# Will this change to a Trainium2 kernel pass its check?

The kernel runs 3 model parts in a row (stable3, qwenmoe, mobilellm) on the 8 cores of one Trainium2 chip. It is written with Tile and Bass and kept as a source tree under src/, which a build step joins into one file. The check builds it, runs it in the instruction-level simulator with the race detector on, and compares the outputs with a reference. The source before the change passes.

## The change

~~~diff
--- a/src/common/exchange.py
+++ b/src/common/exchange.py
@@ -23,8 +23,8 @@
         return self
     def broadcast(self, dst, src, **pattern):
         return self.cc.remote_dma_broadcast_einops(dst, src, remote_sem=self.came, **pattern)
-    def expect(self, count, hold=False):
-        self.cc.wait_inc(self.came, count, acquire=[t[:] for t in self.tensors], block_collective=hold)
+    def expect(self, count):
+        self.cc.wait_inc(self.came, count, acquire=[t[:] for t in self.tensors])
     def rows_to_owners(self, *blocks):
         n = 0
         for dst, src, a, b in blocks:
@@ -32,8 +32,8 @@
                 rows = slice(48 * half, 48 * half + 48)
                 n += self.broadcast(dst[rows, a:b], src[rows, a:b], rearrange="R (S t) n -> S (R t) n", sizes={"t": 6})
         self.expect(n)
-    def features_to_owners(self, dst, src, width, hold=False):
-        self.expect(self.broadcast(dst[:], src[0:48, 0:CORES * width], rearrange="R q (S n) -> S q R n", sizes={"n": width}), hold)
+    def features_to_owners(self, dst, src, width):
+        self.expect(self.broadcast(dst[:], src[0:48, 0:CORES * width], rearrange="R q (S n) -> S q R n", sizes={"n": width}))
     def sequences_to_owners(self, dst, src):
         self.expect(self.broadcast(dst[:].bitcast(F32), src[:].bitcast(F32), rearrange="R (S t) n -> S (R t) n", sizes={"t": 6}))
     def slots_to_all(self, dst, src, rows=None, row=None):
--- a/src/schedule.py
+++ b/src/schedule.py
@@ -37,9 +37,8 @@
     head.run(kit)
     x.at("h2").slots_to_all(mem["ht2"], mem["h2t"], mem["ss2_all"], mem["ss2_row"])
     qwenmoe.run(kit, "qw_down_b0")
-    x.at("y1 parts").features_to_owners(mem["gotf"], mem["part2"], MINE, hold=True)
+    x.at("y1 parts").features_to_owners(mem["gotf"], mem["part2"], MINE)
     stable3_rest.run(kit)
-    x.at("row parts").rows_to_owners((mem["got2"], mem["part2"], 0, 1152), (mem["got_o"], mem["part_o"], 0, 512))
 def third_layer(kit, mem, x):
     nc, outs = kit.nc, kit.outs
     project.run(kit, "mo_up")
@@ -47,6 +46,7 @@
     keys.run(kit)
     qwenmoe.rest(kit, (0,))
     attend.run(kit)
+    x.at("row parts").rows_to_owners((mem["got2"], mem["part2"], 0, 1152), (mem["got_o"], mem["part_o"], 0, 512))
     x.at("mix").slots_to_all(mem["mt_all"], mem["mt"])
     qwenmoe.rest(kit, (1, 2))
     outputs.rows(kit, "y1a", "got2", 0, 3, 384, 1)
~~~

## Review

The diff drops the hold argument, which passed block_collective to wait_inc, and moves the "row parts" exchange from the second layer to after attend.run in third_layer. From the diff's hunk in src/schedule.py: which calls stand between the old and the new place, and which use got2, part2, got_o and part_o?

~~~text
$ cat -n src/schedule.py | sed -n '1,75p'
1	from concourse.engine_type import EngineType
2	from src.common import consts, outputs, vectors
3	from src.common.arena import Arena
4	from src.common.exchange import Exchange, mine_pieces, row_pieces
5	from src.common.kit import Kit
6	from src.common.lines import Line
7	from src.common.stream import Stream
8	from src.mobilellm import attend, finish, keys, mlp, out, project
9	from src.mobilellm import config as mobilellm_config
10	from src.mobilellm.config import MINE
11	from src.qwenmoe import config as qwenmoe_config
12	from src.qwenmoe import head
13	from src.qwenmoe import layer as qwenmoe
14	from src.stable3 import config as stable3_config
15	from src.stable3 import layer as stable3
16	from src.stable3 import rest as stable3_rest
17	def loads(ins):
18	    b = qwenmoe_config.loads_down(ins, "b", qwenmoe_config.B)
19	    return (stable3_config.loads(ins) + qwenmoe_config.loads_in(ins) + qwenmoe_config.loads_down(ins, "a", qwenmoe_config.A)
20	            + stable3_rest.loads(ins) + mobilellm_config.loads_project(ins) + mobilellm_config.loads_past(ins, "k") + b[:1]
21	            + mobilellm_config.loads_past(ins, "v") + b[1:3] + mobilellm_config.loads_out(ins) + b[3:] + mobilellm_config.loads_mlp(ins))
22	def run(tc, ins, outs):
23	    kit = Kit(tc, ins, outs)
24	    mem = kit.mem = Arena(kit.nc)
25	    kit.lines = {name: Line(tc, name) for name in ("xin", "tab", "vin", "small", "place", "pe", "act", "dve", "pool")}
26	    with mem.stack, tc.manual_schedule(engines={EngineType.Pool, EngineType.SP}), Exchange(kit) as x:
27	        kit.stream = Stream(kit, loads(ins))
28	        consts.embed(kit)
29	        first_layer(kit, mem, x)
30	        second_layer(kit, mem, x)
31	        third_layer(kit, mem, x)
32	def first_layer(kit, mem, x):
33	    stable3.run(kit, "qw_up31")
34	    x.at("y0 parts").rows_to_owners((mem["got1"], mem["part1"], 0, 2048))
35	def second_layer(kit, mem, x):
36	    vectors.spread(kit)
37	    head.run(kit)
38	    x.at("h2").slots_to_all(mem["ht2"], mem["h2t"], mem["ss2_all"], mem["ss2_row"])
39	    qwenmoe.run(kit, "qw_down_b0")
40	    x.at("y1 parts").features_to_owners(mem["gotf"], mem["part2"], MINE, hold=True)
41	    stable3_rest.run(kit)
42	    x.at("row parts").rows_to_owners((mem["got2"], mem["part2"], 0, 1152), (mem["got_o"], mem["part_o"], 0, 512))
43	def third_layer(kit, mem, x):
44	    nc, outs = kit.nc, kit.outs
45	    project.run(kit, "mo_up")
46	    x.at("qkv parts").sequences_to_owners(mem["gq"], mem["pq"])
47	    keys.run(kit)
48	    qwenmoe.rest(kit, (0,))
49	    attend.run(kit)
50	    x.at("mix").slots_to_all(mem["mt_all"], mem["mt"])
51	    qwenmoe.rest(kit, (1, 2))
52	    outputs.rows(kit, "y1a", "got2", 0, 3, 384, 1)
53	    outputs.rows(kit, "y0r", "got_o", 0, 1, 512, 7)
54	    out.run(kit, "mo_down")
55	    x.at("h4").mine_to_all(mem["h4a"], mem["h4b"], mem["pay"], mem["ss_row"], mem["ss_all"])
56	    qwenmoe.rest(kit, (3,))
57	    mlp.run(kit)
58	    x.at("rest parts").rows_to_owners((mem["got2"], mem["part2"], 1152, 2048))
59	    x.at("rows").to_rank0(row_pieces(mem["out0"], mem["y0"], 4, 512) + row_pieces(mem["out0"], mem["y0r"], 1, 512, 2048)
60	                          + row_pieces(mem["out1"], mem["y1a"], 3, 384))
61	    x.at("mlp parts").features_to_owners(mem["got4"], mem["part4"], MINE)
62	    nc.sync.dma_start(out=outs[0][:, :], in_=mem["out0"][:])
63	    nc.sync.dma_start(out=outs[1][:, 0:1152], in_=mem["out1"][:])
64	    outputs.rows(kit, "y1b", "got2", 1152, 2, 448, 6)
65	    x.at("rest rows").to_rank0(row_pieces(mem["out1b"], mem["y1b"], 2, 448))
66	    finish.run(kit)
67	    x.at("y2 rows").to_rank0(mine_pieces(mem["out2"], mem["y2"], MINE))
68	    nc.sync.dma_start(out=outs[1][:, 1152:], in_=mem["out1b"][:])
69	    nc.sync.dma_start(out=outs[2][:, :], in_=mem["out2"][:])
~~~

Lines 43-52 place project.run, the qkv parts exchange, keys.run, qwenmoe.rest(kit, (0,)) and attend.run between old and new place; outputs.rows reads got2 and got_o at lines 52-53. Following those tile names from the diff: where in src/ are part2, got2, part_o, got_o and gotf placed, written and read?

~~~text
$ grep -rnE 'part2|got2|part_o|got_o|gotf|"pq"|"gq"|mt_all|"mt"' src
src/qwenmoe/layer.py:23:        shown = down.store(kit, DOWN_A, A, done, mem["part2"])
src/qwenmoe/layer.py:25:        ends(sec, shown, *(mem[t] for t in ("ht2", "silu2", "tmp2", "hid2", "gates", "part2", "place", "y0", "gain2", "tab16",
src/qwenmoe/layer.py:36:            shown = down.store(kit, DOWN_B, B, done, mem["part2"])
src/qwenmoe/layer.py:37:            tensors.append(mem["part2"])
src/stable3/rest.py:21:        shown = deal(kit, [(freed, stream.count_of("st_rest"), mem["part_o"][:], ps)])
src/stable3/rest.py:23:        ends(sec, shown, mem["x_all"], mem["hid1"], mem["tab16"], mem["gain2"], mem["part_o"], mem.bank[0], mem.bank[BANK])
src/mobilellm/queries.py:10:    gq, qk, sel = mem["gq"], mem["qk"], kit.c16["fold6"][:48, 0:32]
src/mobilellm/project.py:12:            mm = nc.tensor.matmul(mem.bank[XT][:rows, 64 * i:64 * i + 48], lhsT=mem["gotf"][:, r, first:first + rows],
src/mobilellm/project.py:46:    pq = mem["pq"]
src/mobilellm/project.py:56:        ends(sec, shown, *(mem[t] for t in ("gotf", "xt", "xg", "sq3", "pq", "ga", "gain2", "tab16", "tab32")),
src/mobilellm/attend.py:25:    tiles = mem["mt"][:].rearrange("p (m k) b -> p m k b", m=3)
src/mobilellm/attend.py:40:        names = ("gq", "stat", "qk", "v_new", "qt", "turn", "sparse", "kt", "p", "pb", "pt", "dg", "pn", "mt", "gain2", "tab16", "tab32", "minus_half")
src/mobilellm/out.py:9:    mix = mem["mt_all"][:].rearrange("p r (k b) -> p k r b", b=SEQ)
src/mobilellm/out.py:34:        for name in ("mt_all", "xt", "x2", "pay", "sq4", "gm", "ss_row", "tab32"):
src/schedule.py:40:    x.at("y1 parts").features_to_owners(mem["gotf"], mem["part2"], MINE, hold=True)
src/schedule.py:42:    x.at("row parts").rows_to_owners((mem["got2"], mem["part2"], 0, 1152), (mem["got_o"], mem["part_o"], 0, 512))
src/schedule.py:46:    x.at("qkv parts").sequences_to_owners(mem["gq"], mem["pq"])
src/schedule.py:50:    x.at("mix").slots_to_all(mem["mt_all"], mem["mt"])
src/schedule.py:52:    outputs.rows(kit, "y1a", "got2", 0, 3, 384, 1)
src/schedule.py:53:    outputs.rows(kit, "y0r", "got_o", 0, 1, 512, 7)
src/schedule.py:58:    x.at("rest parts").rows_to_owners((mem["got2"], mem["part2"], 1152, 2048))
src/schedule.py:64:    outputs.rows(kit, "y1b", "got2", 1152, 2, 448, 6)
src/common/arena.py:9:    "hid2": ([128, 12, 96], BF16), "part2": ([96, 2048], BF16), "part_o": ([96, 512], BF16),
src/common/arena.py:10:    "got2": ([96, 2048], BF16), "got_o": ([96, 512], BF16), "y1a": ([96, 384], BF16), "y1b": ([64, 448], BF16), "y0r": ([32, 512], BF16),
src/common/arena.py:14:    "mt": ([128, 9, 6], BF16), "mt_all": ([128, 8, 54], BF16), "x2": ([128, 2, 48], F32), "sq4": ([128, 2, 48], F32), "pay": ([128, 2, 48], BF16),
src/common/arena.py:18:    "got1": ([96, 2048], BF16), "ht2": ([128, 8, 192], BF16), "gotf": ([48, 8, 144], BF16), "gq": ([48, 1922], BF16),
src/common/arena.py:24:        "kt": (0, [128, 18, 194], BF16), "sparse": (7008, [128, 18 * 134], BF16), "pq": (11840, [48, 1922], BF16), 
src/common/exchange.py:6:    "y0 parts": ("got1",), "h2": ("ht2", "ss2_all"), "y1 parts": ("gotf",), "qkv parts": ("gq",), "row parts": ("got2", "got_o"), "mix": ("mt_all",),
src/common/exchange.py:7:    "h4": ("h4a", "h4b", "ss_all"), "rest parts": ("got2",), "rows": ("out0", "out1"), "mlp parts": ("got4",), "rest rows": ("out1b",),
~~~

The grep lists part2 stored at src/qwenmoe/layer.py lines 23 and 36, the latter likely inside rest, and sent at schedule lines 40, 42 and 58. From that: which columns of part2 does qwenmoe.rest(kit, (0,)) write, now before the moved send of columns 0 to 1152?

~~~text
$ cat -n src/qwenmoe/layer.py | sed -n '1,45p'
1	from src.common.evacuate import ends
2	from src.common.lines import section
3	from src.common.warm import warm
4	from src.qwenmoe import down, experts, scale
5	from src.qwenmoe.config import A, B, DOWN_A, DOWN_B, EXPERTS
6	def run(kit, upto):
7	    nc, mem, lines = kit.nc, kit.mem, kit.lines
8	    with section(kit, "qwenmoe") as sec:
9	        for name in ("sparse", "kt"):
10	            sec.ends(lines["pool"], lines["pool"].inc(nc.gpsimd.memset(mem[name][:], 0.0)), mem[name])
11	        kit.stream.issue(upto)
12	        down.seed(kit, DOWN_A, A)
13	        ready = scale.roots(kit)
14	        read, hid = [lines["dve"].entry] * 2, [lines["dve"].entry]
15	        for e in range(EXPERTS):
16	            experts.matmuls(kit, e, [] if e < 2 else [(lines["dve"], read[e])])
17	            if e == 0:
18	                scaled = scale.spread(kit, ready)
19	            done, shown = experts.hidden(kit, e, scaled, read[e], hid[e])
20	            read.append(done)
21	            hid.append(shown)
22	        done = down.matmuls(kit, "a", DOWN_A, A, hid[1:])
23	        shown = down.store(kit, DOWN_A, A, done, mem["part2"])
24	        warm(kit, 7, 2)
25	        ends(sec, shown, *(mem[t] for t in ("ht2", "silu2", "tmp2", "hid2", "gates", "part2", "place", "y0", "gain2", "tab16",
26	                                          "tab32", "gs2", "ss2_all", "var2", "r2_own", "r2_cols", "minus_half")), *mem.bank)
27	def rest(kit, some):
28	    mem, freed = kit.mem, kit.lines["freed"]
29	    with section(kit, f"qw_rest{some[0]}") as sec:
30	        if 0 in some:
31	            down.seed(kit, DOWN_B, B)
32	        done = down.matmuls(kit, "b", DOWN_B, B, experts=some)
33	        tensors = [mem["hid2"], *(mem.bank[b] for b in DOWN_B)] + [mem["place"], mem["y0"]] * (0 in some)
34	        shown = [(freed, freed.total)]
35	        if 3 in some:
36	            shown = down.store(kit, DOWN_B, B, done, mem["part2"])
37	            tensors.append(mem["part2"])
38	        ends(sec, shown, *tensors)
~~~

The same grep points to src/common/exchange.py lines 6-7, where tiles are named per exchange. What does each exchange acquire and release, and what does expect do with hold?

~~~text
$ cat -n src/common/exchange.py | sed -n '1,75p'
1	import concourse.bass as bass
2	from concourse.engine_type import EngineType
3	from concourse.replica_groups import get_cc_xor_peer_info
4	from src.common.kit import CORES, F32
5	LANDINGS = {
6	    "y0 parts": ("got1",), "h2": ("ht2", "ss2_all"), "y1 parts": ("gotf",), "qkv parts": ("gq",), "row parts": ("got2", "got_o"), "mix": ("mt_all",),
7	    "h4": ("h4a", "h4b", "ss_all"), "rest parts": ("got2",), "rows": ("out0", "out1"), "mlp parts": ("got4",), "rest rows": ("out1b",),
8	    "y2 rows": ("out2",),
9	}
10	class Exchange:
11	    def __init__(self, kit):
12	        self.kit, self.mem = kit, kit.mem
13	        names = dict.fromkeys(t for ts in LANDINGS.values() for t in ts)
14	        self.opened = kit.tc.collective(replica_groups=[list(range(CORES))], shared_outs=[kit.mem[t][:] for t in names], sems=len(LANDINGS))
15	    def __enter__(self):
16	        self.cc = self.opened.__enter__()
17	        self.sem = dict(zip(LANDINGS, self.cc.sems))
18	        return self
19	    def __exit__(self, *what):
20	        return self.opened.__exit__(*what)
21	    def at(self, name):
22	        self.came, self.tensors = self.sem[name], [self.mem[t] for t in LANDINGS[name]]
23	        return self
24	    def broadcast(self, dst, src, **pattern):
25	        return self.cc.remote_dma_broadcast_einops(dst, src, remote_sem=self.came, **pattern)
26	    def expect(self, count, hold=False):
27	        self.cc.wait_inc(self.came, count, acquire=[t[:] for t in self.tensors], block_collective=hold)
28	    def rows_to_owners(self, *blocks):
29	        n = 0
30	        for dst, src, a, b in blocks:
31	            for half in range(2):
32	                rows = slice(48 * half, 48 * half + 48)
33	                n += self.broadcast(dst[rows, a:b], src[rows, a:b], rearrange="R (S t) n -> S (R t) n", sizes={"t": 6})
34	        self.expect(n)
35	    def features_to_owners(self, dst, src, width, hold=False):
36	        self.expect(self.broadcast(dst[:], src[0:48, 0:CORES * width], rearrange="R q (S n) -> S q R n", sizes={"n": width}), hold)
37	    def sequences_to_owners(self, dst, src):
38	        self.expect(self.broadcast(dst[:].bitcast(F32), src[:].bitcast(F32), rearrange="R (S t) n -> S (R t) n", sizes={"t": 6}))
39	    def slots_to_all(self, dst, src, rows=None, row=None):
40	        flat = src[:] if len(src.shape) == 2 else src[:].rearrange("p k t -> p (k t)")
41	        n = self.broadcast(dst[:], flat, repeat="R p f -> S p R f")
42	        if row is not None:
43	            n += self.broadcast(rows[:], row[:], repeat="R o f -> S (R o) f")
44	        self.expect(n)
45	    def mine_to_all(self, slots, stack, pay, row, rows):
46	        n = self.broadcast(slots[:], pay[:, 0, :], repeat="R p f -> S p R f")
47	        n += self.broadcast(stack[:], pay[:16, 1, :], repeat="R q f -> S (R q) f")
48	        n += self.broadcast(rows[:], row[:], repeat="R o f -> S (R o) f")
49	        self.expect(n)
50	    def to_rank0(self, pieces):
51	        for arm in self.kit.tc.SwitchCoreId([EngineType.Pool], n=128):
52	            rank = arm.logical % CORES
53	            peer = get_cc_xor_peer_info(arm.logical, rank, node_id_4=arm.node_id_4)
54	            to = {"rid": peer.peer_routing_id, "pnc": peer.peer_pid, "write_sem": self.came.sem}
55	            moves = [([bass.Src(src)], [bass.Dst(place(rank), **to)]) for place, src in pieces]
56	            engines = [e for e in range(16) if peer.peer_dma_mask >> e & 1]
57	            hands = [moves[i::len(engines)] for i in range(min(len(engines), len(moves)))]
58	            self.cc.remote_dma_fused([bass.RemoteDMATransfer(pieces=hand, dma_engine_mask=1 << e) for e, hand in zip(engines, hands)])
59	            if rank == 0:
60	                come = [get_cc_xor_peer_info(arm.logical + r, r, node_id_4=arm.node_id_4).peer_dma_mask for r in range(CORES)]
61	                self.expect(sum(min(bin(m).count("1"), len(moves)) for m in come))
62	def row_pieces(out, src, blocks, width, first=0):
63	    def place(half, n):
64	        return lambda r: out[48 * half + 6 * r:48 * half + 6 * r + 6, first + width * n:first + width * n + width]
65	    return [(place(half, n), src[32 * n + 6 * half:32 * n + 6 * half + 6, 0:width]) for n in range(blocks) for half in range(2)]
66	def mine_pieces(out, src, width):
67	    def place(n):
68	        return lambda r: out[6 * n:6 * n + 6, width * r:width * r + width]
69	    return [(place(n), src[6 * n:6 * n + 6, :]) for n in range(CORES)]
~~~

Layer lines 35-37 store part2 in rest when 3 is among the experts, so rest(kit, (0,)) does not; exchange lines 14-17 give each exchange its own semaphore, and line 27 acquires the landing tiles, with no release shown. From arena.py in the earlier grep: do part2, part_o, got2 and got_o share bytes with tiles that project, keys or attend fill?

~~~text
$ cat -n src/common/arena.py | sed -n '1,75p'
1	from contextlib import ExitStack
2	from src.common.consts import WIDTH
3	from src.common.kit import BF16, F32
4	FIXED = {
5	    "tab32": ([128, WIDTH], F32), "tab16": ([128, WIDTH], BF16), "place": ([128, 4, 96], BF16), "minus_half": ([128, 12], F32),
6	    "stat": ([128, 64], F32), "x_all": ([96, 2560], BF16), "vec_in": ([10, 512], BF16), "rows": ([4, 864], BF16), "gates_in": ([96, 3], BF16), "vec1f": ([128, 2, 20], F32),
7	    "hid1": ([128, 7, 96], BF16), "y0": ([128, 512], BF16), "gain2": ([128, 512], BF16), "gates": ([128, 4, 96], F32), "ss2_row": ([1, 12], F32),
8	    "ss2_all": ([8, 12], F32), "var2": ([8, 12], F32), "r2_own": ([8, 12], F32),
9	    "hid2": ([128, 12, 96], BF16), "part2": ([96, 2048], BF16), "part_o": ([96, 512], BF16),
10	    "got2": ([96, 2048], BF16), "got_o": ([96, 512], BF16), "y1a": ([96, 384], BF16), "y1b": ([64, 448], BF16), "y0r": ([32, 512], BF16),
11	    "xt": ([128, 2, 48], BF16), "xg": ([128, 2, 48], BF16), "sq3": ([128, 2, 48], F32), "ga": ([128, 2], F32), "turn": ([128, 128], BF16),
12	    "gm": ([128, 2], F32), "qk": ([128, 384], BF16), "v_new": ([32, 384], BF16), "qt": ([128, 3, 4, 6], BF16),
13	    "p": ([108, 193], F32), "pb": ([108, 193], BF16), "pt": ([96, 2, 108], BF16), "dg": ([108, 108], BF16), "pn": ([6, 108], BF16),
14	    "mt": ([128, 9, 6], BF16), "mt_all": ([128, 8, 54], BF16), "x2": ([128, 2, 48], F32), "sq4": ([128, 2, 48], F32), "pay": ([128, 2, 48], BF16),
15	    "ss_row": ([1, 48], F32), "ss_all": ([8, 48], F32), "h4a": ([128, 8, 48], BF16), "h4b": ([128, 48], BF16), "rdiag": ([48, 48], F32),
16	    "r4": ([128, 48], F32), "gate4": ([128, 144], F32), "up4": ([128, 144], F32), "silu4": ([128, 144], F32), "hid4": ([128, 3, 48], BF16),
17	    "part4": ([48, 1152], BF16), "got4": ([48, 8, 144], BF16), "y2": ([48, 144], BF16), "out2": ([48, 1152], BF16),
18	    "got1": ([96, 2048], BF16), "ht2": ([128, 8, 192], BF16), "gotf": ([48, 8, 144], BF16), "gq": ([48, 1922], BF16),
19	    "out0": ([96, 2560], BF16), "out1": ([96, 1152], BF16), "out1b": ([96, 896], BF16),
20	}
21	ZONES = {
22	    "low": {
23	        "z1": (0, [96, 2560], BF16), "ht1": (5120, [128, 20, 96], BF16), "silu1": (8960, [128, 672], F32), "part1": (11648, [96, 2048], BF16),
24	        "kt": (0, [128, 18, 194], BF16), "sparse": (7008, [128, 18 * 134], BF16), "pq": (11840, [48, 1922], BF16), 
25	    },
26	    "high": {
27	        "h2": (0, [128, 512], BF16), "h2t": (1024, [128, 16, 12], BF16), "turn_parts": (1408, [128, 2, 128], F32), "sq2": (2432, [128, 512], F32),
28	        "place32": (4480, [128, 4, 96], F32),
29	        "silu2": (0, [128, 2, 288], F32), "tmp2": (2304, [128, 288], F32),
30	        "gs2": (3456, [128, 288], F32), "r2_cols": (4608, [8, 96], F32),
31	    },
32	}
33	RING = 111 * 1024
34	def size_of(shape, dtype):
35	    n = 4 if dtype == F32 else 2
36	    for d in shape[1:]:
37	        n *= d
38	    return -(-n // 32) * 32
39	class Arena:
40	    def __init__(self, nc):
41	        self.nc, self.stack, self.t = nc, ExitStack(), {}
42	        self.start = -(-nc.sbuf_base // 32) * 32
43	        at = 0
44	        for name, (shape, dtype) in FIXED.items():
45	            self.put(name, shape, dtype, at)
46	            at += size_of(shape, dtype)
47	        for uses in ZONES.values():
48	            for name, (offset, shape, dtype) in uses.items():
49	                self.put(name, shape, dtype, at + offset)
50	            at += max(offset + size_of(shape, dtype) for offset, shape, dtype in uses.values())
51	        self.ring_at = at
52	        self.total = at + RING
53	        self.fence = self.stack.enter_context(nc.sbuf_tensor("arena", [128, self.total // 2], BF16))
54	        self.bank = [self.stack.enter_context(nc.psum_tensor(f"bank{i}", [128, 512], F32)) for i in range(8)]
55	    def put(self, name, shape, dtype, at):
56	        self.t[name] = self.nc.alloc_sbuf_tensor_at(name, shape, dtype, offset=self.start + at)
57	        return self.t[name]
58	    def __getitem__(self, name):
59	        return self.t[name]
~~~

Exchange line 27 shows that hold becomes block_collective of wait_inc, and those lines do not say what it does. In which files of lib/concourse are block_collective, wait_inc and remote_dma_broadcast_einops defined, and where is the flag used?

~~~text
$ grep -rnE 'block_collective|def wait_inc|def remote_dma_broadcast_einops|def remote_dma_fused' lib/concourse
(library or docs, not printed)
~~~

Arena lines 4-50 give part2, part_o, got2 and got_o consecutive fixed places, shared with no zone tile. The grep points to lib/concourse/tile.py lines 607, 655, 716, 734-806 and to an error text at open_sends.py line 656. What does tile.py require of executed waits when block_collective is not set?

~~~text
$ cat -n lib/concourse/tile.py | sed -n '730,808p'
(library or docs, not printed)
~~~

The same grep shows an error text at lib/concourse/open_sends.py line 656 that names a wait_inc with block_collective=True. Under which condition on open sends is that error raised?

~~~text
$ cat -n lib/concourse/open_sends.py | sed -n '595,672p'
(library or docs, not printed)
~~~

The refusal at open_sends.py concerns sends counted on a local_sem; exchange line 25 passes remote_sem alone. By the wait_inc docstring in tile.py, without block_collective the marker on one of the block's own semaphores executes nothing, while later accesses on the same core to the buffers in acquire= wait for the arrivals; the executed Pool wait ahead of this collective's later sends is gone. Open hazards: part2 overwritten under the moved send, gotf read early, got2/got_o read early, Pool order. Which columns do DOWN_A and DOWN_B store, and what uses Pool in src/?

~~~text
$ grep -rnE 'DOWN_A|DOWN_B|^[AB]\b|^A, B|def store|def section|def ends|def deal|gpsimd|lines\["pool"\]|with section|fence' src
src/qwenmoe/down.py:38:def store(kit, banks, cols, done, dst):
src/qwenmoe/config.py:13:A = [(0, 384), (384, 384), (768, 384)]
src/qwenmoe/config.py:14:B = [(1152, 448), (1600, 448)]
src/qwenmoe/config.py:15:DOWN_A, DOWN_B = (4, 5, 6), (5, 6)
src/qwenmoe/layer.py:5:from src.qwenmoe.config import A, B, DOWN_A, DOWN_B, EXPERTS
src/qwenmoe/layer.py:8:    with section(kit, "qwenmoe") as sec:
src/qwenmoe/layer.py:10:            sec.ends(lines["pool"], lines["pool"].inc(nc.gpsimd.memset(mem[name][:], 0.0)), mem[name])
src/qwenmoe/layer.py:12:        down.seed(kit, DOWN_A, A)
src/qwenmoe/layer.py:22:        done = down.matmuls(kit, "a", DOWN_A, A, hid[1:])
src/qwenmoe/layer.py:23:        shown = down.store(kit, DOWN_A, A, done, mem["part2"])
src/qwenmoe/layer.py:29:    with section(kit, f"qw_rest{some[0]}") as sec:
src/qwenmoe/layer.py:31:            down.seed(kit, DOWN_B, B)
src/qwenmoe/layer.py:32:        done = down.matmuls(kit, "b", DOWN_B, B, experts=some)
src/qwenmoe/layer.py:33:        tensors = [mem["hid2"], *(mem.bank[b] for b in DOWN_B)] + [mem["place"], mem["y0"]] * (0 in some)
src/qwenmoe/layer.py:36:            shown = down.store(kit, DOWN_B, B, done, mem["part2"])
src/qwenmoe/head.py:11:    with section(kit, "qw_head") as sec:
src/qwenmoe/scale.py:6:    mem, pool = kit.mem, kit.lines["pool"]
src/stable3/down.py:18:def store(kit, done):
src/stable3/norm.py:40:    kit.lines["pool"].wait(nc.vector, std)
src/stable3/layer.py:7:    with section(kit, "stable3") as sec:
src/stable3/layer.py:13:        pool = lines["pool"]
src/stable3/layer.py:14:        pool.wait(nc.gpsimd, pool.inc(nc.gpsimd.memset(mem["minus_half"][:], -0.5)))
src/stable3/layer.py:20:            sec.ends(pool, pool.inc(nc.gpsimd.memset(mem[name][:], 0.0)), mem[name])
src/stable3/rest.py:14:    with section(kit, "st_rest") as sec:
src/mobilellm/queries.py:48:    nc, mem, st, pool = kit.nc, kit.mem, kit.mem["stat"], kit.lines["pool"]
src/mobilellm/mlp.py:53:    with section(kit, "mo_mlp") as sec:
src/mobilellm/project.py:47:    with section(kit, "mo_project") as sec:
src/mobilellm/finish.py:6:    with section(kit, "mo_finish") as sec:
src/mobilellm/attend.py:33:    with section(kit, "mo_attend") as sec:
src/mobilellm/out.py:10:    with section(kit, "mo_out") as sec:
src/mobilellm/keys.py:7:    with section(kit, "mo_keys") as sec:
src/common/evacuate.py:1:def deal(kit, jobs, order="dve act"):
src/common/evacuate.py:11:def ends(sec, shown, *tensors):
src/common/outputs.py:6:    with section(kit, f"rows_{name}") as sec:
src/common/arena.py:53:        self.fence = self.stack.enter_context(nc.sbuf_tensor("arena", [128, self.total // 2], BF16))
src/common/lines.py:17:    def ends(self, line, count, *tensors):
src/common/lines.py:20:def section(kit, name):
src/common/stream.py:65:    def ends(self, sec):
src/common/rms.py:3:    nc, dve, pool = kit.nc, kit.lines["dve"], kit.lines["pool"]
src/common/rms.py:6:    dve.wait(nc.gpsimd, var)
(47 lines in all)
~~~

config lines 13-15 put DOWN_A stores at columns 0-1152 of part2 and DOWN_B at 1152-2048, so rest's later store lies outside the moved send. From lines.py lines 17-20 in that grep: what orders a send behind a section's stores to part_o and part2?

~~~text
$ cat -n src/common/lines.py | sed -n '1,70p'
1	from contextlib import contextmanager
2	class Line:
3	    def __init__(self, tc, name):
4	        self.sem = tc.alloc_semaphore(name)
5	        self.name = name
6	        self.total = 0
7	        self.entry = 0
8	    def inc(self, inst, n=1):
9	        inst.then_inc(self.sem, n)
10	        self.total += n
11	        return self.total
12	    def wait(self, engine, count):
13	        engine.wait_ge(self.sem, max(0, count - self.entry))
14	class Section:
15	    def __init__(self):
16	        self.done = {}
17	    def ends(self, line, count, *tensors):
18	        self.done.setdefault((line.sem, count - line.entry), []).extend(t[:] for t in tensors)
19	@contextmanager
20	def section(kit, name):
21	    for line in kit.lines.values():
22	        line.entry = line.total
23	    kit.stream.begin()
24	    sec = Section()
25	    with kit.tc.tile_critical(name=name, done=sec.done):
26	        yield sec
27	        kit.stream.ends(sec)
28	        for line in kit.lines.values():
29	            if line.total > line.entry:
30	                sec.done.setdefault((line.sem, line.total - line.entry), [])
~~~

lines.py lines 17-30 give Tile a done count for each named tile; stable3/rest.py lines 21-23 in the earlier grep name part_o. For the moved send of part_o: what in rest.py writes part_o, and where is it declared done?

~~~text
$ cat -n src/stable3/rest.py | sed -n '1,30p'
1	from src.common.evacuate import deal, ends
2	from src.common.lines import section
3	from src.common.products import along
4	from src.common.stream import Load
5	from src.common.warm import warm
6	from src.stable3.config import HID, MAIN
7	BANK = 3
8	def loads(ins):
9	    wd = ins["stable3_w_down"]
10	    src = wd[0:768, MAIN:].rearrange("(k p) n -> p k n", p=128)
11	    return [Load("st_rest", [128, 7, 512], lambda t: [(t[:, 0:6, :], src), (t[:96, 6, :], wd[768:864, MAIN:])])]
12	def run(kit):
13	    nc, mem, freed, stream = kit.nc, kit.mem, kit.lines["freed"], kit.stream
14	    with section(kit, "st_rest") as sec:
15	        w = stream.wait(nc.tensor, "st_rest")
16	        ps = mem.bank[BANK][:96, :]
17	        along(kit, [ps], kit.c16["eighth"][:96, 0:96], [mem["x_all"][:, MAIN:]], True, False)
18	        for i in range(7):
19	            mms = along(kit, [ps], mem["hid1"][:HID[i], i, :], [w[:HID[i], i, :]], False, i == 6)
20	        stream.free(mms[-1], "st_rest")
21	        shown = deal(kit, [(freed, stream.count_of("st_rest"), mem["part_o"][:], ps)])
22	        warm(kit, 0, 7)
23	        ends(sec, shown, mem["x_all"], mem["hid1"], mem["tab16"], mem["gain2"], mem["part_o"], mem.bank[0], mem.bank[BANK])
~~~

The earlier look at schedule.py showed outputs.rows reading got2 and got_o at lines 52-53, now after the moved send at its new place. In src/common/outputs.py: which instructions read these landing tiles, and does a section entry or a line wait hold them for the arrivals?

~~~text
$ cat -n src/common/outputs.py | sed -n '1,25p'
1	from src.common.evacuate import deal, ends
2	from src.common.lines import section
3	from src.common.products import fold
4	def rows(kit, name, got, first, blocks, width, bank):
5	    mem, pe = kit.mem, kit.lines["pe"]
6	    with section(kit, f"rows_{name}") as sec:
7	        ps = mem.bank[bank]
8	        mm = fold(kit, ps, kit.c16["fold12"][:96, :], [mem[got][:, first + width * n:first + width * n + width] for n in range(blocks)], width)
9	        shown = deal(kit, [(pe, pe.inc(mm), mem[name][:], ps[:32 * blocks, 0:width])])
10	        ends(sec, shown, mem[name], mem[got], mem["tab16"], ps)
~~~

The last lines show outputs.rows folding got2 and got_o as section tiles declared at line 10, so the arrival wait rests on Tile's acquire; rest.py line 21 stores part_o and line 23 names it done. No lines for attend, keys or project bodies were opened; what remains open is Tile's entry wait and Pool's work there. What does the check give?

## Verdict

1. The change makes the y1 parts wait a plain marker and moves the row parts exchange from behind stable3_rest.run to behind attend.run (schedule lines 40-50).
2. Hold: before, Pool waited for gotf before later sends; the wait_inc docstring (tile.py lines 739-746) says that later accesses on the same core to the buffers in acquire= wait for the arrivals, although a plain marker on one of the block's own semaphores executes nothing. gotf stays acquired (exchange lines 6, 27), and project line 12 reads it. The refusal in open_sends.py concerns local_sem sends; exchange line 25 passes remote_sem alone.
3. Source overwrite, weighing most: config lines 13-14 give A columns 0-1152 and B 1152-2048. The moved send reads 0-1152, and rest stores only with expert 3 (layer lines 35-37), at schedule line 56. That closes it; part_o is stored at rest.py line 21 and declared at line 23; arena lines 9-10 give it, got2 and got_o fixed places outside the zones.
4. Early read: outputs.rows reads got2 and got_o at schedule lines 52-53, still behind the moved expect; the section's entry wait is likely Tile's and was not read.
5. Counts: exchange line 17 gives one semaphore per exchange name, so row parts and rest parts do not mix.
6. Pool order: row parts now follows qkv parts and precedes mix; got2 and got_o are first read after it, so a cycle is unlikely. The bodies of attend, keys and project were not read; this stays open, weighed low.
7. Outcome: passes.

Forecast: passes.

## The check

~~~text
tile_stack_stable3_qwenmoe_mobilellm.py: 38 modules, 1343 lines
Relative error of output 0 in the simulator: 3.066e-03
Relative error of output 1 in the simulator: 4.715e-03
Relative error of output 2 in the simulator: 6.189e-03
1 passed
~~~

## What the pass rests on

The check passed, which does not show why. The moved arrivals likely rest most on the acquire list at src/common/exchange.py line 27 of the earlier source, since outputs.py line 8 has no explicit wait for got2. Does tile.py refuse a wait_inc lacking a landing tile, or a read of a shared_outs tile that was never acquired?

~~~text
$ grep -rnE 'acquire=|shared_outs|not acquired|without acquir|never acquired|needs? .*acquire' lib/concourse/tile.py
(library or docs, not printed)
~~~

Which lines of the changed src/common/exchange.py name LANDINGS, tensors and acquire, and does got2 appear in the table for another exchange?

~~~text
$ grep -rnE 'LANDINGS|tensors|acquire|got2|got_o' src/common/exchange.py
5:LANDINGS = {
6:    "y0 parts": ("got1",), "h2": ("ht2", "ss2_all"), "y1 parts": ("gotf",), "qkv parts": ("gq",), "row parts": ("got2", "got_o"), "mix": ("mt_all",),
7:    "h4": ("h4a", "h4b", "ss_all"), "rest parts": ("got2",), "rows": ("out0", "out1"), "mlp parts": ("got4",), "rest rows": ("out1b",),
13:        names = dict.fromkeys(t for ts in LANDINGS.values() for t in ts)
14:        self.opened = kit.tc.collective(replica_groups=[list(range(CORES))], shared_outs=[kit.mem[t][:] for t in names], sems=len(LANDINGS))
17:        self.sem = dict(zip(LANDINGS, self.cc.sems))
22:        self.came, self.tensors = self.sem[name], [self.mem[t] for t in LANDINGS[name]]
27:        self.cc.wait_inc(self.came, count, acquire=[t[:] for t in self.tensors])
~~~

Line 980 of tile.py asks for a declared shared_outs tensor, and those lines show no refusal of an unacquired read; exchange line 7 keeps got2 declared through rest parts. So taking got2 from line 6 likely builds. Where in lib/concourse do the uninitialized check and RaceCondition stand?

~~~text
$ grep -rnE 'uninitialized|potentially conflicting|RaceCondition' lib/concourse
(library or docs, not printed)
~~~

The y1a section at schedule line 52 of the earlier source follows attend.run and the mix exchange, and how soon it may start without got2's wait may depend in part on which banks attend holds. From the earlier grep, attend.py lines 33-40 declare its tiles, and y1a takes bank 1: which banks does attend list?

~~~text
$ cat -n src/mobilellm/attend.py | sed -n '1,45p'
1	from src.common.evacuate import deal, ends
2	from src.common.lines import section
3	from src.mobilellm import queries, softmax
4	from src.mobilellm.config import E, FLIP, MIX, PAIRS, PN, QK, ROT, SCORES, SEQ, SS, V
5	def mix(kit, shown):
6	    nc, mem, stream = kit.nc, kit.mem, kit.stream
7	    v = stream.wait(nc.tensor, "mo_v")
8	    shown[0][0].wait(nc.tensor, shown[0][1])
9	    ps = mem.bank[MIX]
10	    for i in range(PAIRS):
11	        for g in range(2):
12	            for s in range(2):
13	                nc.tensor.matmul(ps[64 * g:64 * g + 64, 3 * i:3 * i + 3], lhsT=v[:, 2 * i + g, E * s:E * s + E],
14	                                 rhs=mem["pt"][:, s, 6 * i + 3 * g:6 * i + 3 * g + 3], start=i == 0 and s == 0, stop=False,
15	                                 skip_group_check=True, tile_position=(0, 64 * g))
16	    shown[1][0].wait(nc.tensor, shown[1][1])
17	    pn = mem["pn"][:].rearrange("c (b g h) -> c g b h", b=SEQ, g=6)
18	    cols = ps[:, 0:54].rearrange("p (b m h) -> p m b h", b=SEQ, m=3)
19	    for n in range(6):
20	        m, g = divmod(n, 2)
21	        mm = nc.tensor.matmul(cols[64 * g:64 * g + 64, m], lhsT=mem["v_new"][:SEQ, E * n:E * n + E], rhs=pn[:, n], start=False, stop=n >= 4,
22	                              skip_group_check=True, tile_position=(0, 64 * g))
23	    stream.free(mm, "mo_v")
24	    cols = ps[:, 0:54].rearrange("p (b m h) -> p m h b", b=SEQ, m=3)
25	    tiles = mem["mt"][:].rearrange("p (m k) b -> p m k b", m=3)
26	    done, out = (kit.lines["freed"], stream.count_of("mo_v")), []
27	    for g, name in enumerate(("dve", "act")):
28	        here, there = slice(64 * g, 64 * g + 64), slice(64 - 64 * g, 128 - 64 * g)
29	        out += deal(kit, [(*done, tiles[here, :, g:g + 2, :], cols[here, :, 0:3:2, :]), (*done, tiles[there, :, 2 * g, :], cols[here, :, 1, :])], name)
30	    return out
31	def run(kit):
32	    mem = kit.mem
33	    with section(kit, "mo_attend") as sec:
34	        halves, summed, v_folded = queries.add(kit)
35	        rooted = queries.scales(kit, summed)
36	        ready = queries.rotate(kit, halves)
37	        scale = queries.late(kit, rooted, v_folded)
38	        scored = softmax.scores(kit, ready)
39	        shown = softmax.turn(kit, *softmax.probabilities(kit, scored, scale))
40	        names = ("gq", "stat", "qk", "v_new", "qt", "turn", "sparse", "kt", "p", "pb", "pt", "dg", "pn", "mt", "gain2", "tab16", "tab32", "minus_half")
41	        ends(sec, mix(kit, shown), *(mem[t] for t in names), *(mem.bank[b] for b in {*QK, V, SS, FLIP, ROT, SCORES, MIX, PN}))
~~~

Attend line 41 lists banks by name, so those lines did not show whether bank 1 is among them; the uninitialized check is a separate interpreter option and RaceCondition belongs to the race detector, without saying which fires here. Can the kernel still pass when row parts no longer acquires got2, and which check reports it if not?

The row parts entry of LANDINGS acquires got2, so that the matmuls of outputs.rows for y1a (src/common/outputs.py line 8) wait for the peers' arrivals. The change sends these rows only after attend.run, close to that reader. got2 stays a declared landing tile through rest parts. Without the wait, the tensor engine likely reads columns 0 to 1152 of got2 with no order after the peers' writes, and the race detector should report the pair.

~~~diff
--- a/src/common/exchange.py
+++ b/src/common/exchange.py
@@ -3,7 +3,7 @@
 from concourse.replica_groups import get_cc_xor_peer_info
 from src.common.kit import CORES, F32
 LANDINGS = {
-    "y0 parts": ("got1",), "h2": ("ht2", "ss2_all"), "y1 parts": ("gotf",), "qkv parts": ("gq",), "row parts": ("got2", "got_o"), "mix": ("mt_all",),
+    "y0 parts": ("got1",), "h2": ("ht2", "ss2_all"), "y1 parts": ("gotf",), "qkv parts": ("gq",), "row parts": ("got_o",), "mix": ("mt_all",),
     "h4": ("h4a", "h4b", "ss_all"), "rest parts": ("got2",), "rows": ("out0", "out1"), "mlp parts": ("got4",), "rest rows": ("out1b",),
     "y2 rows": ("out2",),
 }
~~~

Data race: the build likely passes and the race detector should raise RaceCondition on got2, between a peer's row parts write and the tensor engine's read for y1a. An uninitialized read of got2 is the less likely form.

~~~text
tile_stack_stable3_qwenmoe_mobilellm.py: 38 modules, 1343 lines
E   concourse.bass_interp.WorkerRaceCondition: Worker process crashed during simulation: 1 (exit code 1), 3 (exit code 1), 4 (exit code 1), 5 (exit code 1), 6 (exit code 1), 7 (exit code 1)
E   Worker 1 raised bass_rust.RaceCondition: Multi-core race on timed_kernel/got2_115: prior op issued by core 0, current op issued by core 0 (detected on core 0)
E   READ(timed_kernel/got2_115) without proper synchronization with prior op WRITE(timed_kernel/got2_115) that updates collective_4_88 to 2, but this READ only waited on collective_4_88 >= 0.
E   Prior Instruction I-1890 :  PL RemoteDMABroadcastHostgenTriggerAnt out=[dt.bfloat16@timed_kernel/got2_115_set:[[2048, 48], [1, 1152]]] in=[dt.bfloat16@timed_kernel/part2_113_set:[[2048, 48], [1, 1152]]] contiguous_bytes=2304 remote_sem=114 remote_sem_name=collective_4_88 local_sem_update=SyncUpdate(sync_type='semaphore', id=142, ant_name='DMAHOSTGEN3_88', update_mode='sem-add-imm', update_value=16, update_reg=None) src_stride_d=1572864 src_stride_i=262144 src_stride_j=0 dst_stride_s=1572864 dst_stride_i=262144 dst_stride_j=0 dim_i=6 dim_j=1 dst_shared=False cce=0 cce_dtype=0 replica_group_size=8 port_peer_only=False  layer=timed_kernel
E   Current Instruction I-1917 :  PE Matmult wait:S[DMAHOSTGEN0_88]>=48 out=[dt.float32@bank1_set:[[512, 32], [1, 384]]] in=[dt.bfloat16@timed_kernel/got2_115_set:[[2048, 96], [1, 384]], dt.bfloat16@timed_kernel/tab16_95_set+384:[[1106, 96], [1, 32]]] start_tensor_calc=True stop_tensor_calc=True tile_size=(128, 32) tile_position=(0, 0)  layer=timed_kernel
E   Prior WRITE AP: PhysicalAccessPattern(ap=[[2048, 6], [1, 1152]], offset=0, dtype=dt.bfloat16, dynamic_ap_info=None, memref='timed_kernel/got2_115', memsetref='timed_kernel/got2_115_set', shape_register=None, bass_ap=None)
E   Current READ AP: PhysicalAccessPattern(ap=[[2048, 96], [1, 384]], offset=0, dtype=dt.bfloat16, dynamic_ap_info=None, memref='timed_kernel/got2_115', memsetref='timed_kernel/got2_115_set', shape_register=None, bass_ap=None)
E   Shadow view of prior WRITE:1422
E   Shadow view of current READ:1744
E   Prior Instruction Traceback:
E     File "test_sim_stack_stable3_qwenmoe_mobilellm.py", line 1161, in test_tile_stack_stable3_qwenmoe_mobilellm
E       _rtest()
E     File "test_sim_stack_stable3_qwenmoe_mobilellm.py", line 867, in test_tile_stack_stable3_qwenmoe_mobilellm
E       _ret = tile_stack_stable3_qwenmoe_mobilellm_kernel(tc, ins, outs)
E     File "src/main.py:6, in tile_stack_stable3_qwenmoe_mobilellm_kernel
E       schedule__run(tc, ins, outs)
E     File "src/schedule.py:31, in schedule__run
E       schedule__third_layer(kit, mem, x)
E     File "src/schedule.py:49, in schedule__third_layer
E       x.at("row parts").rows_to_owners((mem["got2"], mem["part2"], 0, 1152), (mem["got_o"], mem["part_o"], 0, 512))
E     File "src/common/exchange.py:33, in rows_to_owners
E       n += self.broadcast(dst[rows, a:b], src[rows, a:b], rearrange="R (S t) n -> S (R t) n", sizes={"t": 6})
E     File "src/common/exchange.py:25, in broadcast
E       return self.cc.remote_dma_broadcast_einops(dst, src, remote_sem=self.came, **pattern)
E     File "concourse/tile.py", line 989, in remote_dma_broadcast_einops
E     File "concourse/bass.py", line 830, in remote_dma_broadcast_einops
E   Current Instruction Traceback:
E     File "test_sim_stack_stable3_qwenmoe_mobilellm.py", line 1161, in test_tile_stack_stable3_qwenmoe_mobilellm
E       _rtest()
E     File "test_sim_stack_stable3_qwenmoe_mobilellm.py", line 867, in test_tile_stack_stable3_qwenmoe_mobilellm
E       _ret = tile_stack_stable3_qwenmoe_mobilellm_kernel(tc, ins, outs)
E     File "src/main.py:6, in tile_stack_stable3_qwenmoe_mobilellm_kernel
E       schedule__run(tc, ins, outs)
E     File "src/schedule.py:31, in schedule__run
E       schedule__third_layer(kit, mem, x)
E     File "src/schedule.py:52, in schedule__third_layer
E       common_outputs__rows(kit, "y1a", "got2", 0, 3, 384, 1)
E     File "src/common/outputs.py:8, in common_outputs__rows
...
E     File "src/common/products.py:14, in common_products__fold
E       mm = kit.nc.tensor.matmul(bank[32 * n:32 * n + 32, 0:width], lhsT=sel, rhs=part, start=opens, stop=True, tile_position=(0, 32 * n))
E   caused by RuntimeError: in instruction I-1917: OpDebugInfo(OpDebugInfoData { op_name: None, tensorizer_id: None, filename: Some("tile_stack_stable3_qwenmoe_mobilellm.py"), lineno: Some(381), bass_funcname: Some("common_products__fold"), kernel_name: Some("test_tile_stack_stable3_qwenmoe_mobilellm:timed_kernel"), 
E   (The other workers' errors are in this exception's `raised`, and on stderr.)
1 failed
~~~

## Why

The changed kernel passed with got2 in the LANDINGS entry for "row parts" in src/common/exchange.py. With got2 taken out, the race detector raised RaceCondition: the y1a matmul read got2 having waited on collective_4_88 >= 0, while the "row parts" broadcast of part2 into got2 updates it to 2. The message names core 0 as issuer of both, so the reported write is core 0's own. That run bears out the arrival wait on got2. The runs do not isolate the dropped hold on "y1 parts", the move itself, or the part2 columns (0 to 1152 sent, 1152 to 2048 stored later by qwenmoe.rest). In these runs, y1a's read of got2 held with got2 in the "row parts" acquire list and raced without it.

Read before the verdict: src/schedule.py:1-75, src/qwenmoe/layer.py:1-45, src/common/exchange.py:1-75, src/common/arena.py:1-75, lib/concourse/tile.py:730-808, lib/concourse/open_sends.py:595-672, src/common/lines.py:1-70, src/stable3/rest.py:1-30, src/common/outputs.py:1-25.
